# Will this change to a Trainium2 kernel pass its check?

The kernel runs 3 model parts in a row (gemma1b, dsv2, olmo1) on the 8 cores of one Trainium2 chip. It is written with Tile and Bass and kept as a source tree under src/, which a build step joins into one file. The check builds it, runs it in the instruction-level simulator with the race detector on, and compares the outputs with a reference. The source before the change passes.

## The change

~~~diff
--- a/src/gemma1b/finish.py
+++ b/src/gemma1b/finish.py
@@ -1,7 +1,7 @@
 from src.common.consts import Batch
 from src.common.kit import ALU, F32, I32
 from src.common.norms import squares, token_scale
-from src.common.ops import act_copy, tt, turn
+from src.common.ops import act_copy, copy, tt, turn
 from src.gemma1b.config import EACH, KT
 from src.gemma1b.mlp import total
 from src.gemma1b.out import norm_end, norm_room, norm_start, own
@@ -26,21 +26,33 @@
     a = token_scale(k, norm_room(k, g)[0], ready, scale, 2048, bank, ones)
     k.m["yr", g] = k.exchange.gather(sb[f"yr{g}"].bitcast(I32)[:].rearrange("p r a b -> p r (a b)"), src.bitcast(I32)[:].rearrange("p a b -> p (a b)"),
                                       "R p f -> S p R f", after=[a, k.m["y0b", g]])
-def turn_rows(k, g, banks):
-    sb, done, before = k.sb, [], k.m.get("y0 read")
-    k.pe.wait(k.m["y0b", g])
+def _turn(k, n, src, out, banks):
+    done = []
     for b, k0, k1 in ((banks[0], 0, 5), (banks[1], 5, 9)):
         k.pe.wait(k.banks.free[b])
         for kt in range(k0, k1):
-            t = turn(k, k.banks.turn(b, EACH, 128, 128 * (kt - k0)), y0_of(k, g)[:, kt, :], k.c["ident"], mark=kt == k1 - 1)
-        k.act.wait(t, before)
-        e = k.banks.free[b] = act_copy(k, sb["y0_tok"][:, 128 * k0 : 128 * k1], k.banks.turn(b, EACH, 128 * (k1 - k0)))
+            t = turn(k, k.banks.turn(b, n, 128, 128 * (kt - k0)), src[:, kt, :], k.c["ident"], mark=kt == k1 - 1)
+        k.act.wait(t)
+        e = k.banks.free[b] = act_copy(k, out[:, 128 * k0 : 128 * k1], k.banks.turn(b, n, 128 * (k1 - k0)))
         done.append(e)
+    return done
+def spread_rows(k, g):
+    k.pool.wait(k.m["yr", g], k.m["up done", 2])
+    out = k.sb[f"y0_side{g}"][:].rearrange("p k (r t) -> p r k t", r=8)
+    k.m["y0 side", g] = copy(k.pool, out, k.sb[f"yr{g}"][:, :, 0:9, :])
+def turn_all_rows(k, g, banks):
+    k.pe.wait(k.m["y0 side", g])
+    k.act.wait(k.m["up done", 2])
+    done = _turn(k, 128, k.sb[f"y0_side{g}"], k.sb[f"y0_rows{g}"], banks)
+    k.m["rows", f"y0_{g}"] = k.stream.load(k.rows[f"y0_{g}"][:, :], k.sb[f"y0_rows{g}"][:], done)
+def turn_rows(k, g, banks):
+    sb = k.sb
+    k.pe.wait(k.m["y0b", g])
+    done = _turn(k, EACH, y0_of(k, g), sb["y0_tok"], banks)
     k.act.wait(done)
     batch = Batch(k, k.act, f"y0_own{g}")
-    batch.load(k.y0_own[EACH * g : EACH * g + EACH, :], sb["y0_tok"][:])
+    batch.load(k.y0_own[:, :], sb["y0_tok"][:])
     k.m["y0 read"] = batch.mark()
-    k.m.setdefault("y0 own", []).append(k.m["y0 read"])
 def send_rows(k):
-    k.m["rows", "y0"] = k.exchange.gather(k.rows["y0"][:, :, :], k.y0_own[:, :], after=k.m["y0 own"])
+    k.m["rows", "y0_2"] = k.exchange.gather(k.rows["y0_2"][:, :, :], k.y0_own[:, :], after=[k.m["y0 read"]])
 
--- a/src/gemma1b/plan.py
+++ b/src/gemma1b/plan.py
@@ -7,6 +7,7 @@
         ("w_q", [128, 9, 256], BF), ("w_o", [128, 2, 1152], BF),
         *((f"w_{way}{a}", [128, 8, 9, 16 - 8 * a], BF) for way in ("src", "dst") for a in (0, 1)))
     row("B", 0, ("w_gate", [128, KT * FF + PAD], BF), ("w_up", [128, KT * FF + PAD], BF), ("w_down", [128, 7, 1152], BF))
+    row("B", 0, *((f"y0_side{g}", [128, KT, 128], BF) for g in (0, 1)), *((f"y0_rows{g}", [128, 1152], BF) for g in (0, 1)))
     row("C", 22656, ("junk", [128, 3, 1152], BF), ("x48", [48, 1152], BF))
     at = row("D", 0, ("mask", [128, 2, 384], BF), ("cos", [128, 3, 128], BF), ("sin", [128, 3, 128], BF), ("head_gains", [1, 512], BF),
              ("ck", [128, 3, 256], F32), ("sk", [128, 3, 256], F32), ("cq", [128, 2, 256], F32), ("sq", [128, 2, 256], F32),
--- a/src/main.py
+++ b/src/main.py
@@ -19,18 +19,18 @@
     gemma_plan.place(k)
     dsv2_plan.place(k)
     olmo1_plan.place(k)
-    shapes = {"y0": [8, 48, 1152], "y1_0": [128, 8, 256], "y1_1a": [128, 8, 128], "y1_1b": [128, 8, 128], "y2": [48, 8, 256]}
+    shapes = {"y0_0": [128, 1152], "y0_1": [128, 1152], "y0_2": [8, 16, 1152], "y1_0": [128, 8, 256], "y1_1a": [128, 8, 128],
+              "y1_1b": [128, 8, 128], "y2": [48, 8, 256]}
     rows = k.rows = {name: nc.dram_tensor(f"rows_{name}", shape, BF, addr_space="Shared") for name, shape in shapes.items()}
-    k.y0_own = nc.dram_tensor("y0_own", [48, 1152], BF)
+    k.y0_own = nc.dram_tensor("y0_own", [16, 1152], BF)
     done = {}
     with tc.tile_critical(name="all", done=done):
         schedule.run(k)
         done.update(k.finished.done())
     store = lambda out, in_: nc.sync.dma_start(out=out, in_=in_, cond=k.sp_pid == 0, max_dma_last_dim=2304)
-    for g in range(3):
-        for c in (0, 576):
-            out = outs[0][128 * g : 128 * g + 128, c : c + 576].rearrange("(r i) d -> r i d", r=8)
-            store(out, rows["y0"][:, 16 * g : 16 * g + 16, c : c + 576])
+    for g in (0, 1):
+        store(outs[0][128 * g : 128 * g + 128, :], rows[f"y0_{g}"][:, :])
+    store(outs[0][256:384, :], rows["y0_2"].rearrange("r i d -> (r i) d"))
     store(outs[1][0:128, :], rows["y1_0"].rearrange("p r c -> p (r c)"))
     store(outs[2][:, :], rows["y2"].rearrange("p r c -> p (r c)"))
     halves = outs[1][128:256, :].rearrange("p (r i c) -> p i r c", r=8, i=2)
--- a/src/phases/dsv2.py
+++ b/src/phases/dsv2.py
@@ -44,6 +44,7 @@
     attend.turn_probs(k, 0, 1, 3)
     attend.mix(k, 0, 0, 6)
     attend.mix(k, 0, 1, 7)
+    finish.spread_rows(k, 0)
 def second_half(k):
     gemma1b_down(k, 2)
     lift_half(k, 1, (4, 5, 0, 1))
@@ -53,8 +54,9 @@
     attend.scores(k, 1, 1, 5)
     out.send(k, 0, 2)
     mlp.zero_rows(k)
+    finish.spread_rows(k, 1)
     attend.softmax(k, 1, (4, 5))
-    finish.turn_rows(k, 0, (0, 1))
+    finish.turn_all_rows(k, 0, (0, 1))
     finish.start(k, 2, 6)
     finish.end(k, 2, 7)
     attend.turn_probs(k, 1, 0, 2)
@@ -67,5 +69,5 @@
     stream_for_mlp(k, 1)
     second_half(k)
     stream_for_mlp(k, 2)
-    finish.turn_rows(k, 1, (2, 3))
+    finish.turn_all_rows(k, 1, (2, 3))
 
--- a/src/phases/last.py
+++ b/src/phases/last.py
@@ -24,7 +24,7 @@
     project.prepare(k)
     down(0, 0, 1, 2, 3, banks=(5, 6, 7, 5))
     out.send(k, 1, 4)
-    k.m["kT free"] = k.m["up done", 2]
+    k.m["kT free"] = [k.m["up done", 2], k.m["rows", "y0_0"], k.m["rows", "y0_1"]]
     inputs.load_keys(k, 0, k.m["query", 1, 1])
     for i in range(3):
         inputs.load_projection(k, i, k.m["down 1", 2])
@@ -63,7 +63,7 @@
     turn_keys(k, (6, 7), 8, 9, 10, 11)
     inputs.load_values(k, 0, k.m["keys read", 2])
     rows.rows(k, 0, 5)
-    for name in ("y0", "y1_0"):
+    for name in ("y0_0", "y0_1", "y0_2", "y1_0"):
         k.finished.output(k.sp, name)
     attend.scores(k, 0, 96, 4)
     up(2, 3)
~~~

## Review

The change moves the turning of y0 rows for groups 0 and 1 into 128-row tiles in plan row B. Which lines of src/ set or await the marks up done, kT free, y0 read, yr and the rows marks?

~~~text
$ grep -rnE 'up done|kT free|y0 read|"yr"|y0_own|"rows"|f"yr|y0_tok' src
src/olmo1/project.py:38:    dve.wait(k.m["o_qkv"], k.m["o_scale"], k.m["y0 read"])
src/olmo1/out.py:19:    k.m["rows", "y2"] = k.exchange.gather(k.rows["y2"][:, :, :], tok[:], "R p c -> S p R c", after=[a])
src/olmo1/keys.py:12:    lane.wait(t, k.m["kT free"])
src/main.py:24:    k.y0_own = nc.dram_tensor("y0_own", [48, 1152], BF)
src/gemma1b/mlp.py:26:    k.m["up done", g] = t
src/gemma1b/plan.py:20:        at = row("D", at, (f"h_src{g}", [128, KT, EACH], BF), (f"yr_src{g}", [128, KT + 2, EACH], BF))
src/gemma1b/plan.py:21:    at = row("D", at, ("y0_tok", [16, 1152], BF))
src/gemma1b/finish.py:12:    return k.sb[f"yr_src{g}"][:, 0:9, :]
src/gemma1b/finish.py:22:    sb, src = k.sb, k.sb[f"yr_src{g}"]
src/gemma1b/finish.py:27:    k.m["yr", g] = k.exchange.gather(sb[f"yr{g}"].bitcast(I32)[:].rearrange("p r a b -> p r (a b)"), src.bitcast(I32)[:].rearrange("p a b -> p (a b)"),
src/gemma1b/finish.py:30:    sb, done, before = k.sb, [], k.m.get("y0 read")
src/gemma1b/finish.py:37:        e = k.banks.free[b] = act_copy(k, sb["y0_tok"][:, 128 * k0 : 128 * k1], k.banks.turn(b, EACH, 128 * (k1 - k0)))
src/gemma1b/finish.py:40:    batch = Batch(k, k.act, f"y0_own{g}")
src/gemma1b/finish.py:41:    batch.load(k.y0_own[EACH * g : EACH * g + EACH, :], sb["y0_tok"][:])
src/gemma1b/finish.py:42:    k.m["y0 read"] = batch.mark()
src/gemma1b/finish.py:43:    k.m.setdefault("y0 own", []).append(k.m["y0 read"])
src/gemma1b/finish.py:45:    k.m["rows", "y0"] = k.exchange.gather(k.rows["y0"][:, :, :], k.y0_own[:, :], after=k.m["y0 own"])
src/phases/last.py:27:    k.m["kT free"] = k.m["up done", 2]
src/phases/last.py:43:    inputs.load_values(k, 2, k.m["y0 read"])
src/phases/dsv2.py:22:        inputs.load_up(k, "gate", 8, k.m["yr", 1].ready)
src/common/finished.py:8:        lane.wait(self.k.m["rows", name])
src/common/finished.py:15:        rest = [k.sb[n][:] for n in sorted(k.sb.used)] + [b[:] for b in k.banks.f32] + [k.y0_own[:]]
src/dsv2/project.py:6:    return k.sb[f"yr{g}"][:, :, 0:9, :]
src/dsv2/project.py:8:    return k.sb[f"yr{g}"].bitcast(F32)[:].rearrange("p r a b -> p r (a b)")[:, :, 72:88]
src/dsv2/project.py:11:    k.pe.wait(k.m["yr", g], k.m["d_wkv"], k.banks.free[bank])
src/dsv2/project.py:16:    k.dve.wait(t, k.m["yr", g])
src/dsv2/project.py:26:    k.pe.wait(k.m["yr", g], k.m["d_wq"], k.banks.free[bank])
src/dsv2/project.py:30:    k.dve.wait(t, k.m["yr", g])
src/dsv2/rows.py:10:    k.m["rows", name] = k.exchange.gather(k.rows[name][:, :, :], sb["y1_tok"][:, tile, at], "R p c -> S p R c", after=[e])
src/dsv2/plan.py:10:    at = row("D", 43712, *((f"yr{h}", [128, 8, 11, 16], BF) for h in (0, 1)),
src/dsv2/out.py:20:        x = sb[f"yr{g}"][:, :, bass.ds((k.dve_pid * 2 + m) % YT, 1), :]
~~~

In which order do the lines of src/phases/dsv2.py run the start, send, softmax and row turning?

~~~text
$ cat -n src/phases/dsv2.py | sed -n '1,75p'
1	from src.dsv2 import attend, inputs, lift, mlp, out, project
2	from src.gemma1b import finish
3	from src.gemma1b import mlp as g_mlp
4	from src.phases.mlp import gemma1b_down, late_end
5	def queries(k, g, banks):
6	    for part, bank in zip((2, 0, 1), banks):
7	        project.query_tile(k, g, part, bank)
8	    project.rotate_queries(k, g, banks[0])
9	def lift_half(k, g, banks):
10	    a, b, c, d = banks
11	    lift.latent_squares(k, g)
12	    lift.keys(k, g, 0, a)
13	    lift.keys(k, g, 1, b)
14	    lift.latent_scales(k, g, c)
15	    lift.values(k, g, d)
16	    lift.scale_keys(k, g, 0, a)
17	    lift.scale_keys(k, g, 1, b)
18	def stream_for_mlp(k, part):
19	    if part == 0:
20	        inputs.load_up(k, "gate", 0, [k.m["y", 0].ready, k.m["x1", 2], k.m["y_attn", 1]])
21	        inputs.load_up(k, "gate", 4, k.m["y", 1].ready)
22	        inputs.load_up(k, "gate", 8, k.m["yr", 1].ready)
23	    elif part == 1:
24	        inputs.load_tiles(k, "w_o", 0, 16, k.m["kvT", 0].ready)
25	        for name, k0 in (("gate", 12), ("up", 0), ("up", 4), ("up", 8)):
26	            inputs.load_up(k, name, k0)
27	        inputs.load_up(k, "up", 12, k.m["d_mix", 0])
28	    else:
29	        inputs.load_down(k, range(6), k.m["xg", 0])
30	def first_half(k):
31	    project.latents(k, 0, 4)
32	    late_end(k)
33	    project.rotate_keys(k, 0, 5)
34	    queries(k, 0, (5, 6, 7))
35	    g_mlp.late_product(k, 2)
36	    lift_half(k, 0, (4, 5, 2, 3))
37	    project.latents(k, 1, 0)
38	    attend.scores(k, 0, 0, 6)
39	    attend.scores(k, 0, 1, 7)
40	    attend.softmax(k, 0, (6, 7))
41	    project.rotate_keys(k, 1, 1)
42	    queries(k, 1, (5, 0, 1))
43	    attend.turn_probs(k, 0, 0, 2)
44	    attend.turn_probs(k, 0, 1, 3)
45	    attend.mix(k, 0, 0, 6)
46	    attend.mix(k, 0, 1, 7)
47	def second_half(k):
48	    gemma1b_down(k, 2)
49	    lift_half(k, 1, (4, 5, 0, 1))
50	    out.w_o(k, 0, 3)
51	    out.residual(k, 0, 3)
52	    attend.scores(k, 1, 0, 4)
53	    attend.scores(k, 1, 1, 5)
54	    out.send(k, 0, 2)
55	    mlp.zero_rows(k)
56	    attend.softmax(k, 1, (4, 5))
57	    finish.turn_rows(k, 0, (0, 1))
58	    finish.start(k, 2, 6)
59	    finish.end(k, 2, 7)
60	    attend.turn_probs(k, 1, 0, 2)
61	    attend.turn_probs(k, 1, 1, 3)
62	    attend.mix(k, 1, 0, 0)
63	    attend.mix(k, 1, 1, 1)
64	def dsv2_attention(k):
65	    stream_for_mlp(k, 0)
66	    first_half(k)
67	    stream_for_mlp(k, 1)
68	    second_half(k)
69	    stream_for_mlp(k, 2)
70	    finish.turn_rows(k, 1, (2, 3))
~~~

The diff puts spread_rows 0 at the end of first_half; the row turning of group 0 stands in second_half, that of group 1 at the end of dsv2_attention; kT free was only up done 2. Which lines of src/ define the stream loads and the Batch, and in which files?

~~~text
$ grep -rnE 'class |def gather|def load|k\.stream|k\.exchange =' src
src/olmo1/inputs.py:5:def load_keys(k, chunk, after):
src/olmo1/inputs.py:6:    k.m["keys", chunk] = k.stream.load(k.sb["o_keys"][:, chunk % PLACES], _slots(k.ins["olmo1_k_past"], CHUNK * chunk, CHUNK), after)
src/olmo1/inputs.py:7:def load_projection(k, i, after):
src/olmo1/inputs.py:8:    k.m["o_w", i] = k.stream.load(k.sb["o_w"][:, i], tiles(k.ins[f"olmo1_w_{'qkv'[i]}"], 0, 16), after)
src/olmo1/inputs.py:9:def load_values(k, part, after):
src/olmo1/inputs.py:12:    k.m.setdefault("o_v", []).append(k.stream.load(out, _slots(k.ins["olmo1_v_past"], first, count), after))
src/olmo1/inputs.py:13:def load_wo(k, after):
src/olmo1/inputs.py:14:    k.m["o_wo"] = k.stream.load(k.sb["o_wo"][:], tiles(k.ins["olmo1_w_o"], 0, 16), after)
src/gemma1b/inputs.py:12:def load_x(k, *tiles_):
src/gemma1b/inputs.py:18:def load_last_x(k):
src/gemma1b/inputs.py:19:    k.m["x"].append(k.stream.load(k.sb["x_tok"][:, 2, :], k.ins["gemma1b_x"][256:384, :]))
src/gemma1b/inputs.py:22:def load_keys(k):
src/gemma1b/inputs.py:26:def load_qkv(k, name, after=()):
src/gemma1b/inputs.py:27:    k.m[name] = k.stream.load(*_by_row(k, name), after)
src/gemma1b/inputs.py:28:def load_tables(k):
src/gemma1b/inputs.py:33:def load_x48(k):
src/gemma1b/inputs.py:35:    k.m["x48"] = [k.stream.load(x48[16 * g : 16 * g + 16, :], x[bass.ds(k.sp_pid * 16 + 128 * g, 16), :]) for g in range(GROUPS)]
src/gemma1b/inputs.py:36:def load_out(k):
src/gemma1b/inputs.py:37:    k.m["w_o"] = k.stream.load(k.sb["w_o"][:], tiles(k.ins["gemma1b_w_o"], 0, 2))
src/gemma1b/inputs.py:38:def load_up(k, name, part, k0, k1, after=()):
src/gemma1b/inputs.py:41:    k.m.setdefault((name, part), []).append(k.stream.load(out, tiles(k.ins[f"gemma1b_{name}"], k0, k1)[:, :, c0:c1], after))
src/gemma1b/inputs.py:42:def load_down(k, k0, k1, after=()):
src/gemma1b/inputs.py:45:        k.m.setdefault("w_down", []).append(k.stream.load(k.sb["w_down"][:, k0:full, :], tiles(down, k0, full), after))
src/gemma1b/inputs.py:47:        k.m.setdefault("w_down", []).append(k.stream.load(k.sb["w_down"][0:n, 6, :], down[768:864, :], after))
src/gemma1b/inputs.py:51:def load_head_gains(k):
src/gemma1b/inputs.py:56:def load_own(k):
src/gemma1b/inputs.py:63:def load_mask(k):
src/common/finished.py:1:class Finished:
src/common/kit.py:14:class Kit:
src/common/arena.py:5:class Arena:
src/common/banks.py:2:class Banks:
src/common/stream.py:4:class Stream:
src/common/stream.py:8:    def load(self, out, in_, after=(), run=None):
src/common/lanes.py:1:class Mark:
src/common/lanes.py:4:class Lane:
src/common/consts.py:24:class Batch:
src/common/consts.py:27:    def load(self, out, in_):
src/common/consts.py:32:def load_ident(k):
src/common/consts.py:37:def load_gain(k):
src/common/consts.py:41:def load_tables(k):
(57 lines in all)
~~~

The row tensors are in address space Shared. Which lines of lib/concourse handle the address space Shared, in allocation and in the simulator?

~~~text
$ grep -rnE 'addr_space.*Shared|Shared.*addr_space|== "Shared"|shared_dram|shared_hbm' lib/concourse
(library or docs, not printed)
~~~

Where in lib/concourse is collect_shared_hbm_mems defined, so that the set of shared tensors can be read next?

~~~text
$ grep -rnE 'def (collect_shared_hbm_mems|allocate_pair_shared_hbm_mems|_tells_of_shared_hbm)' lib/concourse
(library or docs, not printed)
~~~

The search pointed to lib/concourse/bass_interp_rust.pyi line 1018. Which tensors count as pair shared, and which cores share one backing, according to these lines?

~~~text
$ cat -n lib/concourse/bass_interp_rust.pyi | sed -n '985,1050p'
(library or docs, not printed)
~~~

What does src/common/stream.py do for a load: which queue, which waits, which semaphore, and does it hold a condition on the core?

~~~text
$ cat -n src/common/stream.py | sed -n '1,40p'
1	from src.common.lanes import Mark
2	def tiles(dram, k0, k1, p=128):
3	    return dram[p * k0 : p * k1, :].rearrange("(k p) c -> p k c", p=p)
4	class Stream:
5	    def __init__(self, k, depth=16):
6	        self.k, self.depth, self.count = k, depth, 0
7	        self.ring = [k.tc.alloc_semaphore(f"stream{i}") for i in range(depth)]
8	    def load(self, out, in_, after=(), run=None):
9	        sp = self.k.sp
10	        sp.wait(after)
11	        turn, slot = divmod(self.count, self.depth)
12	        self.count += 1
13	        if turn:
14	            sp.wait(Mark(self.ring[slot], 16 * turn))
15	        sp.eng.dma_start(out=out, in_=in_, **({"max_dma_last_dim": run} if run else {})).then_inc(self.ring[slot], 16)
16	        return Mark(self.ring[slot], 16 * (turn + 1))
~~~

The stub gives cores 2k and 2k+1, within one process and where both are among the core ids handed over, the same arrays for DRAM memories with addr_space Shared, and load in src/common/stream.py issues its DMA on sp with no core condition. Which library lines say how the detector judges two writes of a pair, such as identical bytes or an exemption?

~~~text
$ grep -rnE 'pair.?writ|same bytes|identical (bytes|data|values)|benign|both siblings|[Ss]hared HBM|pair-HBM|pair-shared|both cores of' lib/concourse
(library or docs, not printed)
~~~

Which operation of src/gemma1b/mlp.py does the mark up done come from, and does it follow the last reads of w_gate that lie under the four new tiles?

~~~text
$ cat -n src/gemma1b/mlp.py | sed -n '1,75p'
1	from src.common.kit import ACT, ALU
2	from src.common.ops import act_copy, activate, copy, mm, tt
3	from src.gemma1b.config import EACH, FF, HIDDEN, KT
4	def up_tile(k, g, j, banks):
5	    sb, pe, (h0, size), slot = k.sb, k.pe, HIDDEN[j], j % 2
6	    for w, bank in zip(("w_gate", "w_up"), banks):
7	        pe.wait(k.m["hT", g], k.m[w, int(j > 3)], k.m["pad"], k.banks.free[bank])
8	        for kt in range(KT):
9	            t = mm(k, k.banks.acc(bank, 128, 128), sb[w][:, FF * kt + h0 : FF * kt + h0 + 128], sb[f"hT{g}"][:, :, kt, :],
10	                   kt == 0, kt == KT - 1, mark=kt == KT - 1)
11	        if w == "w_gate":
12	            k.act.wait(t, k.m.get(("act1 free", slot)))
13	            a = k.banks.free[bank] = activate(k, sb["act1"][0:size, slot, :], k.banks.acc(bank, size, 128), ACT.Gelu_apprx_tanh)
14	    k.dve.wait(a, t)
15	    e = tt(k.dve, sb[f"hid{g}"][0:size, j, :], sb["act1"][0:size, slot, :], k.banks.acc(banks[1], size, 128), ALU.mult)
16	    k.banks.free[banks[1]] = k.m["act1 free", slot] = k.m["hid", g, j] = e
17	def late_tile(k, g, j, banks):
18	    sb, (h0, size) = k.sb, HIDDEN[j]
19	    for w, bank, out in (("w_gate", banks[0], sb["gate2"]), ("w_up", banks[1], sb[f"hid{g}"])):
20	        k.pe.wait(k.m["hT", g], k.banks.free[bank])
21	        for kt in range(KT):
22	            t = mm(k, k.banks.acc(bank, 128, 128), sb[w][:, FF * kt + h0 : FF * kt + h0 + 128], sb[f"hT{g}"][:, :, kt, :],
23	                   kt == 0, kt == KT - 1, mark=kt == KT - 1)
24	        k.dve.wait(t)
25	        k.m["late", g] = k.banks.free[bank] = copy(k.dve, out[0:size, j, :], k.banks.acc(bank, size, 128))
26	    k.m["up done", g] = t
27	LATE = ((slice(0, 128), slice(0, 6)), (slice(0, HIDDEN[-1][1]), slice(6, 7)))
28	def late_gelu(k, g):
29	    k.act.wait(k.m["late", g])
30	    for rows, tiles in LATE:
31	        k.m["late gelu"] = activate(k, k.sb["gate2"][rows, tiles, :], k.sb["gate2"][rows, tiles, :], ACT.Gelu_apprx_tanh)
32	def late_product(k, g):
33	    sb = k.sb
34	    k.dve.wait(k.m["late gelu"])
35	    for rows, tiles in LATE:
36	        hid = sb[f"hid{g}"][rows, tiles, :]
37	        e = tt(k.dve, hid, sb["gate2"][rows, tiles, :], hid, ALU.mult)
38	    for j in range(len(HIDDEN)):
39	        k.m["hid", g, j] = e
40	def down_part(k, g, c, bank, on_act):
41	    sb, pe = k.sb, k.pe
42	    y = k.banks.acc(bank, 128, 384).rearrange("p (m s t) -> p m s t", m=3, s=8)
43	    pe.wait(k.m["w_down"], k.banks.free[bank])
44	    for m in range(3 * c, 3 * c + 3):
45	        for j, (_, size) in enumerate(HIDDEN):
46	            pe.wait(k.m["hid", g, j])
47	            t = mm(k, k.banks.acc(bank, 128, 128, 128 * (m - 3 * c)), sb["w_down"][0:size, j, 128 * m : 128 * m + 128], sb[f"hid{g}"][0:size, j, :],
48	                   j == 0, j == 6, mark=j == 6)
49	    lane = k.act if on_act else k.dve
50	    lane.wait(t)
51	    out = sb[f"y_src{g}"][:, :, 3 * c : 3 * c + 3, :].rearrange("p s m t -> p m s t")
52	    e = k.banks.free[bank] = act_copy(k, out, y) if on_act else copy(k.dve, out, y)
53	    k.m["y part", g, c] = e
54	    if c == 2:
55	        k.m["down 1", g] = t
56	        k.m["y", g] = k.exchange.scatter(sb[f"y_dst{g}"][:], sb[f"y_src{g}"][:], "R p S k t -> S p R k t", after=[k.m["y part", g, i] for i in range(3)])
57	def total(k, g, bank):
58	    y = k.banks.acc(bank, 128, KT * EACH)
59	    k.pe.wait(k.m["y", g], k.banks.free[bank])
60	    for r in range(8):
61	        t = mm(k, y, k.c["ident"], k.sb[f"y_dst{g}"][:, r, :, :], r == 0, r == 7, mark=r == 7)
62	    return y.rearrange("p (k t) -> p k t", k=KT), t
~~~

The search for pair writes pointed to lib/concourse/bass_interp.py near line 875 and lines 1701 to 1790. What does the replay at those later lines do with a plain write of the sibling that carries no pair number?

~~~text
$ cat -n lib/concourse/bass_interp.py | sed -n '1698,1777p'
(library or docs, not printed)
~~~

The mirror record from line 1699 holds the sibling's access with no data field, so equal bytes are not visible in it; line 1782 describes its replay. Which detector method receives a plain local write there?

~~~text
$ cat -n lib/concourse/bass_interp.py | sed -n '1776,1812p'
(library or docs, not printed)
~~~

up_tile in src/gemma1b/mlp.py sets no up done, late_tile line 26 does. Do the lines of src/phases/mlp.py put every late tile of group 2 before the first spread_rows?

~~~text
$ cat -n src/phases/mlp.py | sed -n '1,70p'
1	from src.common import act_tables
2	from src.dsv2 import fold
3	from src.dsv2 import inputs as d_inputs
4	from src.gemma1b import attend, finish, inputs, mlp, out
5	UP = ((0, 2), (1, 3))
6	def stream_for_dsv2(k):
7	    inputs.load_up(k, "w_up", 1, 0, 9, k.m["hT", 0])
8	    d_inputs.load_kv(k)
9	    d_inputs.load_tiles(k, "w_lift", 0, 4)
10	    inputs.load_down(k, 0, 3)
11	    inputs.load_down(k, 3, 7)
12	    d_inputs.load_tiles(k, "w_q", 0, 16, [k.m["head scale", "q", 1], k.m["xo"]])
13	def gemma1b_down(k, g, banks=(0, 1, 2)):
14	    for c in range(3):
15	        mlp.down_part(k, g, c, banks[c], c == 1)
16	def beside_up(k, n):
17	    return {
18	        0: [lambda: attend.turn_probs(k, 1, 4), lambda: attend.mix(k, 1, 5)],
19	        1: [lambda: out.partial(k, 1, ((6, 0, 5, False), (7, 5, 4, True)))],
20	        2: [lambda: fold.turn_tables(k, 4)],
21	        9: [lambda: out.late_residual(k, 0, 4, 5)],
22	        11: [lambda: out.late_residual(k, 1, 4, 5)],
23	        12: [lambda: out.late_residual(k, 2, 4, 5)],
24	        13: [lambda: out.late_residual(k, 3, 4, 5)],
25	    }.get(n, []) + {
26	        7: [lambda: fold.fold_tile(k, "wkv", 0), lambda: fold.fold_tile(k, "wkv", 1)],
27	        8: [lambda: fold.fold_tile(k, "wkv", 2), lambda: fold.fold_tile(k, "wkv", 3)],
28	        9: [lambda: fold.fold_tile(k, "wkv", 4), lambda: fold.fold_lift(k, 0)],
29	        10: [lambda: fold.fold_tile(k, "wkv", 5), lambda: fold.fold_lift(k, 1)],
30	        11: [lambda: fold.fold_tile(k, "wkv", 6), lambda: fold.fold_lift(k, 2)],
31	        12: [lambda: fold.fold_tile(k, "wkv", 7), lambda: fold.fold_lift(k, 3)],
32	        13: [lambda: fold.fold_tile(k, "wkv", 8)],
33	    }.get(n, [])
34	def late(k, j):
35	    mlp.late_tile(k, 2, j, UP[j % 2])
36	def gemma1b_mlp(k):
37	    for n, (g, j) in enumerate([(g, j) for js in (range(4), range(4, 7)) for g in (0, 1) for j in js]):
38	        mlp.up_tile(k, g, j, UP[j % 2])
39	        for step in beside_up(k, n):
40	            step()
41	    act_tables.use(k, "exp")
42	    d_inputs.pad(k, [k.m["x1", 2], k.m["y_attn", 1]])
43	    for n, bank in enumerate((4, 5, 6, 7, 4, 5)):
44	        mlp.down_part(k, n // 3, n % 3, bank, n % 3 == 1)
45	        if n > 2:
46	            fold.fold_tile(k, "wq", n - 3)
47	    d_inputs.zero_down(k)
48	    late(k, 0)
49	    finish.start(k, 0, 7)
50	    fold.fold_tile(k, "wq", 3)
51	    finish.end(k, 0, 4)
52	    late(k, 1)
53	    finish.send(k, 0, 5)
54	    fold.fold_tile(k, "wq", 4)
55	    late(k, 2)
56	    finish.start(k, 1, 6)
57	    fold.fold_tile(k, "wq", 5)
58	    finish.end(k, 1, 7)
59	    fold.fold_tile(k, "wq", 6)
60	    late(k, 3)
61	    finish.send(k, 1, 4)
62	    for j in (7, 8):
63	        fold.fold_tile(k, "wq", j)
64	def late_end(k):
65	    act_tables.use(k, "gelu")
66	    for j in (4, 5, 6):
67	        late(k, j)
68	    mlp.late_gelu(k, 2)
69	    act_tables.use(k, "exp")
~~~

The replay lines hand a plain sibling write without a pair number to handle_sibling_access as a write, and src/phases/mlp.py lines 66 and 67 put late tiles 4 to 6 before spread_rows. The internals of that method were not visible. Does the detector report the two unordered local writes of a pair to rows_y0_0?

## Verdict

1. The change replaces the y0 gather for groups 0 and 1 by a local copy of yr, a turn, and a stream load on every core into rows_y0_0 and rows_y0_1.
2. Region B: the new tiles lie over w_gate. spread_rows waits on up done 2 (mlp.py line 26), which late_end sets after tiles 4 to 6, before the first spread. keys.py line 12 waits on kT free, which now includes both row loads.
3. Order: the new waits point to earlier work on the lines read; no cycle was found.
4. The heaviest risk: main.py line 23 (line 24 after the change) makes these tensors Shared. The stub read from line 1018 on gives cores 2k and 2k+1 the same array, within one process and where both are among the core ids handed over.
5. stream.py line 15 has no core condition, so both cores write the same bytes, each counted on its own semaphore, with no order between them.
6. Before, a gather of the exchange wrote the y0 rows. A local DMA likely has no pair write number and is replayed as a sibling write. Equal values do not order it.
7. The detector's internals remain open, but a data race is the likely outcome.

Forecast: data race.

## The check

~~~text
tile_stack_gemma1b_dsv2_olmo1.py: 47 modules, 1874 lines
E   concourse.bass_interp.WorkerRaceCondition: Worker process crashed during simulation: 1 (exit code 1), 2 (exit code 1), 3 (exit code 1), 4 (exit code 1), 5 (exit code 1), 6 (exit code 1), 7 (exit code 1), 8 (exit code 1)
E   Worker 1 raised bass_rust.RaceCondition: Serialization hazard (Pool instruction with Q7 core 0 writing SBUF partitions 64-79 then Pool instruction with Q7 core 4 writing SBUF partitions 64-79): the earlier instruction is Pool instruction #54 and engine Pool is only synchronized with Pool instructions through #53 when the current instruction issues; two Q7 cores both reading, or both writing, the same 16 SBUF partitions at the same time can corrupt data and hang the Pool engine (seen on trn2 hardware). Make the Pool engine wait for the earlier instruction's completion before it issues the current one.
E   Earlier instruction:
E   I-1566 :  PL Memset wait:S[lane_pool]>=27 out=[dt.bfloat16@timed_kernel/d_down_162_set+796672:[[12288, 64], [1, 2048]]] mode=Const constant=0  update:S[lane_pool]++1 layer=timed_kernel
E   Current instruction:
E   I-2128 :  PL TensorCopy wait:S[lane_pe]>=145 out=[dt.bfloat16@timed_kernel/y0_side0_107_set:[[1152, 128], [16, 8], [128, 9], [1, 16]]] in=[dt.bfloat16@timed_kernel/yr0_167_set:[[1408, 128], [176, 8], [1, 144]]]  update:S[lane_pool]++1 layer=timed_kernel
E   (The other workers' errors are in this exception's `raised`, and on stderr.)
1 failed
~~~

## Finding the cause

The output names a serialization hazard on Pool between the d_down memset and the y0_side0 copy, not the pair writes that the verdict weighed most. Which lines of src/ issue work on Pool, and which of them wait on pool.last?

~~~text
$ grep -rnE 'pool|gpsimd' src
src/olmo1/project.py:11:    k.pool.wait(k.pool.last)
src/olmo1/project.py:12:    k.m["ones_f"] = k.pool.done(k.nc.gpsimd.memset(sb.tiny("ones_f", [128, 1], F32)[:], 1.0))
src/gemma1b/inputs.py:50:        k.m["pad"] = k.pool.done(k.nc.gpsimd.memset(k.sb[name][:, KT * FF : KT * FF + PAD], 0.0))
src/gemma1b/inputs.py:57:    c, own = Batch(k, k.pool, "gemma_own"), bass.ds(k.pool_pid % 2, 1)
src/gemma1b/inputs.py:64:    c, own, mask = Batch(k, k.pool, "gemma_mask"), bass.ds(k.pool_pid % 2, 1), inline(k, "gemma_mask", masks())
src/gemma1b/finish.py:40:    k.pool.wait(k.m["yr", g], k.m["up done", 2])
src/gemma1b/finish.py:42:    k.m["y0 side", g] = copy(k.pool, out, k.sb[f"yr{g}"][:, :, 0:9, :])
src/gemma1b/qkv.py:44:    sb, dve, pool, n = k.sb, k.dve, k.pool, _rows(what, i)
src/gemma1b/qkv.py:52:    pool.wait(a, k.m.get(("kr free", slot)))
src/gemma1b/qkv.py:53:    tt(pool, kr[:, 0:128], t1[:, 0:128], t2[:, 128:256], ALU.subtract)
src/gemma1b/qkv.py:54:    k.m["t free", slot] = k.m["kr", what, i] = tt(pool, kr[:, 128:256], t1[:, 128:256], t2[:, 0:128], ALU.add)
src/gemma1b/out.py:2:from src.common.norms import over_tiles, over_tokens, pooled_end, pooled_start, squares, token_scale
src/gemma1b/out.py:90:        k.m["late scale"] = pooled_start(k, sb["nsq"][:, :, cols], sq, total, D, bank)
src/gemma1b/out.py:92:        scale, t = pooled_end(k, sb["n_total"][:], k.m["late scale"], bank)
src/gemma1b/out.py:96:        k.m["late scale"] = pooled_start(k, norm_room(k, 2)[0], k.m["x1 sq", 2], sb["n_total"][:], D, bank)
src/gemma1b/out.py:98:        scale, t = pooled_end(k, sb["n_total"][:], k.m["late scale"], bank)
src/phases/last.py:85:    k.pool.wait(k.exchange.all_read)
src/schedule.py:10:    k.finished.output(k.pool, "y1_1b")
src/schedule.py:11:    k.pool.wait(k.exchange.all_read)
src/common/finished.py:4:        self.lanes = (k.pe, k.act, k.dve, k.pool, k.sp)
src/common/kit.py:21:        self.pool = Lane(tc, nc.gpsimd, "pool")
src/common/kit.py:33:        self.sp_pid, self.pool_pid = nc.sync.partition_id(), nc.gpsimd.partition_id()
src/common/consts.py:43:    table, batch = k.sb.tiny("tables", [128, len(parts), 128], BF), Batch(k, k.pool, "tables")
src/common/consts.py:50:        k.m[name] = k.pool.done(nc.gpsimd.memset(sb.tiny(name, [128, 128], BF)[:], value))
src/common/consts.py:51:    nc.gpsimd.memset(sb.tiny("minus_half", [128, 1], F32)[:], -0.5)
src/common/consts.py:52:    k.m["eps"] = k.pool.done(nc.gpsimd.memset(sb.tiny("eps", [128, 1], F32)[:], 1e-6))
src/common/consts.py:60:    batch, at = Batch(k, k.pool, "consts2"), 0
src/common/exchange.py:9:        pool = self.k.pool
src/common/exchange.py:10:        pool.wait(after)
src/common/exchange.py:13:        trigger = pool.eng.remote_dma_broadcast_einops(out, in_, remote_sem=arrived, local_sem=read, **word)
src/common/exchange.py:15:        mark.read = Mark(read, pool.eng.remote_dma_broadcast_local_sem_inc)
src/common/exchange.py:22:            self.k.m["prime_src"] = self.k.pool.done(self.k.nc.gpsimd.memset(sb.tiny("prime_src", [128, 2], F32)[:], 0.0))
src/common/norms.py:24:def pooled_start(k, sq, ready, total, dim, bank):
src/common/norms.py:32:    k.pool.wait(a, k.m["eps"])
src/common/norms.py:33:    return tt(k.pool, total, total, k.sb["minus_half"][0:n, :], ALU.pow)
src/common/norms.py:34:def pooled_end(k, total, ready, bank):
src/dsv2/inputs.py:7:    batch = Batch(k, k.pool, "dsv2_small")
src/dsv2/inputs.py:23:    k.pool.wait(after)
src/dsv2/inputs.py:25:        k.m["d_pad"] = k.pool.done(k.nc.gpsimd.memset(k.sb[name][:, 16 * FF : 16 * FF + PAD], 0.0))
src/dsv2/inputs.py:28:        k.pool.wait(k.pool.last)
(47 lines in all)
~~~

Does copy in src/common/ops.py record the instruction through done, so that the lane's last mark is it?

~~~text
$ cat -n src/common/ops.py | sed -n '1,50p'
1	from src.common.kit import ACT, X
2	def mm(k, out, lhsT, rhs, start, stop, mark=False):
3	    inst = k.nc.tensor.matmul(out, lhsT=lhsT, rhs=rhs, start=start, stop=stop)
4	    return k.pe.done(inst) if mark else None
5	def turn(k, out, in_, ident, mark=False):
6	    inst = k.nc.tensor.transpose(out, in_, ident)
7	    return k.pe.done(inst) if mark else None
8	def activate(k, out, in_, func, scale=1.0, bias=None, accum=None):
9	    kw = {} if bias is None else {"bias": bias}
10	    return k.act.done(k.nc.scalar.activation(out, in_, func, scale=scale, accum_out=accum, **kw))
11	def act_copy(k, out, in_, scale=1.0):
12	    return activate(k, out, in_, ACT.Copy, scale=scale)
13	def tt(lane, out, a, b, op):
14	    return lane.done(lane.eng.tensor_tensor(out=out, in0=a, in1=b, op=op))
15	def ts(lane, out, a, s1, op0, s2=None, op1=None):
16	    if op1 is None:
17	        return lane.done(lane.eng.tensor_scalar(out=out, in0=a, scalar1=s1, scalar2=None, op0=op0))
18	    return lane.done(lane.eng.tensor_scalar(out=out, in0=a, scalar1=s1, scalar2=s2, op0=op0, op1=op1))
19	def stt(lane, out, a, s, b, op0, op1):
20	    return lane.done(lane.eng.scalar_tensor_tensor(out=out, in0=a, scalar=s, in1=b, op0=op0, op1=op1))
21	def rsqrt(k, out, log, a, scale, eps):
22	    t = activate(k, log, a, ACT.Ln, scale=scale, bias=eps)
23	    k.act.wait(t)
24	    return activate(k, out, log, ACT.Exp, scale=-0.5)
25	def copy(lane, out, a):
26	    return lane.done(lane.eng.tensor_copy(out=out, in_=a))
27	def rowmax(k, out, a):
28	    return k.dve.done(k.nc.vector.reduce_max(out=out, in_=a, axis=X))
~~~

Do the workers in check.log agree on one race, or does some line there name rows_y0_0 or another instruction?

~~~text
$ grep -rnE 'RaceCondition|rows_y0|hazard|Earlier instruction|Current instruction|  I-[0-9]+ :' check.log
30:bass_rust.RaceCondition: Serialization hazard (Pool instruction with Q7 core 0 writing SBUF partitions 64-79 then Pool instruction with Q7 core 4 writing SBUF partitions 64-79): the earlier instruction is Pool instruction #54 and engine Pool is only synchronized with Pool instructions through #53 when the current in
48:bass_rust.RaceCondition: Serialization hazard (Pool instruction with Q7 core 0 writing SBUF partitions 64-79 then Pool instruction with Q7 core 4 writing SBUF partitions 64-79): the earlier instruction is Pool instruction #54 and engine Pool is only synchronized with Pool instructions through #53 when the current in
66:bass_rust.RaceCondition: Serialization hazard (Pool instruction with Q7 core 0 writing SBUF partitions 64-79 then Pool instruction with Q7 core 4 writing SBUF partitions 64-79): the earlier instruction is Pool instruction #54 and engine Pool is only synchronized with Pool instructions through #53 when the current in
84:bass_rust.RaceCondition: Serialization hazard (Pool instruction with Q7 core 0 writing SBUF partitions 64-79 then Pool instruction with Q7 core 4 writing SBUF partitions 64-79): the earlier instruction is Pool instruction #54 and engine Pool is only synchronized with Pool instructions through #53 when the current in
102:bass_rust.RaceCondition: Serialization hazard (Pool instruction with Q7 core 0 writing SBUF partitions 64-79 then Pool instruction with Q7 core 4 writing SBUF partitions 64-79): the earlier instruction is Pool instruction #54 and engine Pool is only synchronized with Pool instructions through #53 when the current i
120:bass_rust.RaceCondition: Serialization hazard (Pool instruction with Q7 core 0 writing SBUF partitions 64-79 then Pool instruction with Q7 core 4 writing SBUF partitions 64-79): the earlier instruction is Pool instruction #54 and engine Pool is only synchronized with Pool instructions through #53 when the current i
138:bass_rust.RaceCondition: Serialization hazard (Pool instruction with Q7 core 0 writing SBUF partitions 64-79 then Pool instruction with Q7 core 4 writing SBUF partitions 64-79): the earlier instruction is Pool instruction #54 and engine Pool is only synchronized with Pool instructions through #53 when the current i
156:bass_rust.RaceCondition: Serialization hazard (Pool instruction with Q7 core 0 writing SBUF partitions 64-79 then Pool instruction with Q7 core 4 writing SBUF partitions 64-79): the earlier instruction is Pool instruction #54 and engine Pool is only synchronized with Pool instructions through #53 when the current i
174:E   concourse.bass_interp.WorkerRaceCondition: Worker process crashed during simulation: 1 (exit code 1), 2 (exit code 1), 3 (exit code 1), 4 (exit code 1), 5 (exit code 1), 6 (exit code 1), 7 (exit code 1), 8 (exit code 1)
[cut]
~~~

The eight reports listed from check.log show the same Pool hazard text with instruction 54; worker 1 names the d_down memset and the y0_side0 copy, and copy calls lane.done. The earlier list was cut within src/dsv2, after line 28 of src/dsv2/inputs.py. Which lines of src/dsv2 issue work on Pool?

~~~text
$ grep -rnE 'pool|gpsimd|pooled' src/dsv2
src/dsv2/inputs.py:7:    batch = Batch(k, k.pool, "dsv2_small")
src/dsv2/inputs.py:23:    k.pool.wait(after)
src/dsv2/inputs.py:25:        k.m["d_pad"] = k.pool.done(k.nc.gpsimd.memset(k.sb[name][:, 16 * FF : 16 * FF + PAD], 0.0))
src/dsv2/inputs.py:28:        k.pool.wait(k.pool.last)
src/dsv2/inputs.py:29:        k.m["d_down zeros"] = k.pool.done(k.nc.gpsimd.memset(k.sb["d_down"][rows, 5, :], 0.0))
src/dsv2/mlp.py:14:            k.pool.wait(k.pool.last)
src/dsv2/mlp.py:15:            k.m["d_zeros"] = k.pool.done(k.nc.gpsimd.memset(k.sb[f"d_hid{g}"][rows, 5, :], 0.0))
src/dsv2/fold.py:29:    k.pool.wait(k.m["dsv2_small"])
src/dsv2/fold.py:32:            k.m["wide"] = copy(k.pool, _wide(k)[:, at, i], k.sb[f"d_{name}"][:, i, :].unsqueeze(1).to_broadcast([128, 4, 32]))
src/dsv2/out.py:44:    k.pool.wait(a, k.pool.last)
src/dsv2/out.py:45:    k.m["x2_scale", g] = tt(k.pool, scale[:], total[:], sb["minus_half"][:], ALU.pow)
~~~

In what order do the lines of src/dsv2/inputs.py wait and clear d_down, and is its last memset recorded through done?

~~~text
$ cat -n src/dsv2/inputs.py | sed -n '18,50p'
18	def load_up(k, name, k0, after=()):
19	    k1 = k0 + 4
20	    out = k.sb[f"d_{name}"][:, FF * k0 : FF * k1].rearrange("p (k c) -> p k c", c=FF)
21	    k.m.setdefault(f"d_{name}", []).append(k.stream.load(out, tiles(k.ins[f"dsv2_w_{name}"], k0, k1), after))
22	def pad(k, after):
23	    k.pool.wait(after)
24	    for name in ("d_gate", "d_up"):
25	        k.m["d_pad"] = k.pool.done(k.nc.gpsimd.memset(k.sb[name][:, 16 * FF : 16 * FF + PAD], 0.0))
26	def zero_down(k):
27	    for rows in (slice(32, 64), slice(64, 128)):
28	        k.pool.wait(k.pool.last)
29	        k.m["d_down zeros"] = k.pool.done(k.nc.gpsimd.memset(k.sb["d_down"][rows, 5, :], 0.0))
30	def load_down(k, hidden, after):
31	    for j in hidden:
32	        rows = 128 if j < 5 else HIDDEN[5][1]
33	        src = k.ins["dsv2_w_down"][128 * j : 128 * j + rows, :]
34	        k.m.setdefault("d_down", []).append(k.stream.load(k.sb["d_down"][0:rows, j, :], src, [after, k.m["folded"], k.m["d_down zeros"]], run=1024))
~~~

Which lines of src/ define zero_rows?

~~~text
$ grep -rnE 'def zero_rows|zero_rows|def _zero|memset' src
src/olmo1/project.py:12:    k.m["ones_f"] = k.pool.done(k.nc.gpsimd.memset(sb.tiny("ones_f", [128, 1], F32)[:], 1.0))
src/gemma1b/inputs.py:50:        k.m["pad"] = k.pool.done(k.nc.gpsimd.memset(k.sb[name][:, KT * FF : KT * FF + PAD], 0.0))
src/phases/dsv2.py:56:    mlp.zero_rows(k)
src/common/consts.py:50:        k.m[name] = k.pool.done(nc.gpsimd.memset(sb.tiny(name, [128, 128], BF)[:], value))
src/common/consts.py:51:    nc.gpsimd.memset(sb.tiny("minus_half", [128, 1], F32)[:], -0.5)
src/common/consts.py:52:    k.m["eps"] = k.pool.done(nc.gpsimd.memset(sb.tiny("eps", [128, 1], F32)[:], 1e-6))
src/common/exchange.py:22:            self.k.m["prime_src"] = self.k.pool.done(self.k.nc.gpsimd.memset(sb.tiny("prime_src", [128, 2], F32)[:], 0.0))
src/dsv2/inputs.py:25:        k.m["d_pad"] = k.pool.done(k.nc.gpsimd.memset(k.sb[name][:, 16 * FF : 16 * FF + PAD], 0.0))
src/dsv2/inputs.py:29:        k.m["d_down zeros"] = k.pool.done(k.nc.gpsimd.memset(k.sb["d_down"][rows, 5, :], 0.0))
src/dsv2/mlp.py:11:def zero_rows(k):
src/dsv2/mlp.py:15:            k.m["d_zeros"] = k.pool.done(k.nc.gpsimd.memset(k.sb[f"d_hid{g}"][rows, 5, :], 0.0))
~~~

Which lines of src/common name Pool?

~~~text
$ grep -rnE 'pool|gpsimd' src/common
src/common/finished.py:4:        self.lanes = (k.pe, k.act, k.dve, k.pool, k.sp)
src/common/kit.py:21:        self.pool = Lane(tc, nc.gpsimd, "pool")
src/common/kit.py:33:        self.sp_pid, self.pool_pid = nc.sync.partition_id(), nc.gpsimd.partition_id()
src/common/consts.py:43:    table, batch = k.sb.tiny("tables", [128, len(parts), 128], BF), Batch(k, k.pool, "tables")
src/common/consts.py:50:        k.m[name] = k.pool.done(nc.gpsimd.memset(sb.tiny(name, [128, 128], BF)[:], value))
src/common/consts.py:51:    nc.gpsimd.memset(sb.tiny("minus_half", [128, 1], F32)[:], -0.5)
src/common/consts.py:52:    k.m["eps"] = k.pool.done(nc.gpsimd.memset(sb.tiny("eps", [128, 1], F32)[:], 1e-6))
src/common/consts.py:60:    batch, at = Batch(k, k.pool, "consts2"), 0
src/common/exchange.py:9:        pool = self.k.pool
src/common/exchange.py:10:        pool.wait(after)
src/common/exchange.py:13:        trigger = pool.eng.remote_dma_broadcast_einops(out, in_, remote_sem=arrived, local_sem=read, **word)
src/common/exchange.py:15:        mark.read = Mark(read, pool.eng.remote_dma_broadcast_local_sem_inc)
src/common/exchange.py:22:            self.k.m["prime_src"] = self.k.pool.done(self.k.nc.gpsimd.memset(sb.tiny("prime_src", [128, 2], F32)[:], 0.0))
src/common/norms.py:24:def pooled_start(k, sq, ready, total, dim, bank):
src/common/norms.py:32:    k.pool.wait(a, k.m["eps"])
src/common/norms.py:33:    return tt(k.pool, total, total, k.sb["minus_half"][0:n, :], ALU.pow)
src/common/norms.py:34:def pooled_end(k, total, ready, bank):
~~~

Lines 14, 28 and 44 of the src/dsv2 files showed Pool work that waits on pool.last first; zero_down records both memsets through done. Line 40 of src/gemma1b/finish.py has no such wait. Does that wait clear the named hazard, and is the pair write reported afterwards?

The message names Pool instruction 54, the memset of d_down on partitions 64 to 127 (src/dsv2/inputs.py lines 26 to 29), and the TensorCopy into y0_side0. The Q7 cores split the two instructions differently: Q7 core 0 writes partitions 64 to 79 in the memset and Q7 core 4 writes them in the copy. When the copy issues, Pool is synchronized with its own instructions through 53 only. Other Pool instructions wait on pool.last, as at src/dsv2/inputs.py line 28, src/dsv2/mlp.py line 14 and src/dsv2/out.py line 44. The new spread_rows, at src/gemma1b/finish.py line 40, waits for yr and up done 2 but not for pool.last, so the added copy set the hazard off.

~~~diff
--- a/src/gemma1b/finish.py
+++ b/src/gemma1b/finish.py
@@ -37,7 +37,7 @@
         done.append(e)
     return done
 def spread_rows(k, g):
-    k.pool.wait(k.m["yr", g], k.m["up done", 2])
+    k.pool.wait(k.pool.last, k.m["yr", g], k.m["up done", 2])
     out = k.sb[f"y0_side{g}"][:].rearrange("p k (r t) -> p r k t", r=8)
     k.m["y0 side", g] = copy(k.pool, out, k.sb[f"yr{g}"][:, :, 0:9, :])
 def turn_all_rows(k, g, banks):
~~~

The serialization hazard between the memset and the copy should disappear, because Pool then waits for instruction 54. The kernel likely passes; the open risk is a race report for the two cores of a pair, which write the same bytes of the Shared tensors rows_y0_0 and rows_y0_1.

~~~text
tile_stack_gemma1b_dsv2_olmo1.py: 47 modules, 1874 lines
E   concourse.bass_interp.WorkerRaceCondition: Worker process crashed during simulation: 2 (exit code 1), 3 (exit code 1), 4 (exit code 1), 8 (exit code 1)
E   Worker 2 raised bass_rust.RaceCondition: Multi-core race on rows_y0_0: prior op issued by core 0, current op issued by core 1 (detected on core 1)
E   WRITE(rows_y0_0) without proper synchronization with prior op WRITE(rows_y0_0) that updates core 0 sem 121 to 32, but this WRITE only waited on core 0 sem 121 >= 16. The current op is SDMA packets on HWDGE queue of SP (qSPDynamicHW) engines 0,1,2,3,4,5,6,7,8,9,10,11,12,13,14,15 (#31 on engine 0).
E   Prior Instruction I-2369 :  SP DMACopy wait:S[stream15]>=16 out=[dt.bfloat16@rows_y0_0_set:[[1152, 128], [1, 1152]]] in=[dt.bfloat16@timed_kernel/y0_rows0_109_set:[[1152, 128], [1, 1152]]] queue=qSPDynamicHW mode=Copy oob_is_err=True cce_op=AluOpType.bypass single_packet=False ant_dge_precooked=True  update:S[stream15]+=16 layer=timed_kernel
E   Current Instruction I-2369 :  SP DMACopy wait:S[stream15]>=16 out=[dt.bfloat16@rows_y0_0_set:[[1152, 128], [1, 1152]]] in=[dt.bfloat16@timed_kernel/y0_rows0_109_set:[[1152, 128], [1, 1152]]] queue=qSPDynamicHW mode=Copy oob_is_err=True cce_op=AluOpType.bypass single_packet=False ant_dge_precooked=True  update:S[stream15]+=16 layer=timed_kernel
E   Prior WRITE AP: PhysicalAccessPattern(ap=[[1152, 128], [1, 1152]], offset=0, dtype=dt.bfloat16, dynamic_ap_info=None, memref='rows_y0_0', memsetref='rows_y0_0_set', shape_register=None, bass_ap=None)
E   Current WRITE AP: PhysicalAccessPattern(ap=[[1152, 128], [1, 1152]], offset=0, dtype=dt.bfloat16, dynamic_ap_info=None, memref='rows_y0_0', memsetref='rows_y0_0_set', shape_register=None, bass_ap=None)
E   Shadow view of prior WRITE:1239
E   Shadow view of current WRITE:1239
E   Prior Instruction Traceback:
E     File "test_sim_stack_gemma1b_dsv2_olmo1.py", line 1161, in test_tile_stack_gemma1b_dsv2_olmo1
E       _rtest()
E     File "test_sim_stack_gemma1b_dsv2_olmo1.py", line 867, in test_tile_stack_gemma1b_dsv2_olmo1
E       _ret = tile_stack_gemma1b_dsv2_olmo1_kernel(tc, ins, outs)
E     File "src/main.py:28, in tile_stack_gemma1b_dsv2_olmo1_kernel
E       schedule__run(k)
E     File "src/schedule.py:6, in schedule__run
E       phases_dsv2__dsv2_attention(k)
E     File "src/phases/dsv2.py:70, in phases_dsv2__dsv2_attention
E       phases_dsv2__second_half(k)
E     File "src/phases/dsv2.py:59, in phases_dsv2__second_half
E       gemma1b_finish__turn_all_rows(k, 0, (0, 1))
E     File "src/gemma1b/finish.py:47, in gemma1b_finish__turn_all_rows
E       k.m["rows", f"y0_{g}"] = k.stream.load(k.rows[f"y0_{g}"][:, :], k.sb[f"y0_rows{g}"][:], done)
E     File "src/common/stream.py:15, in load
E       sp.eng.dma_start(out=out, in_=in_, **({"max_dma_last_dim": run} if run else {})).then_inc(self.ring[slot], 16)
E   Current Instruction Traceback:
E     File "test_sim_stack_gemma1b_dsv2_olmo1.py", line 1161, in test_tile_stack_gemma1b_dsv2_olmo1
E       _rtest()
E     File "test_sim_stack_gemma1b_dsv2_olmo1.py", line 867, in test_tile_stack_gemma1b_dsv2_olmo1
E       _ret = tile_stack_gemma1b_dsv2_olmo1_kernel(tc, ins, outs)
E     File "src/main.py:28, in tile_stack_gemma1b_dsv2_olmo1_kernel
E       schedule__run(k)
E     File "src/schedule.py:6, in schedule__run
E       phases_dsv2__dsv2_attention(k)
E     File "src/phases/dsv2.py:70, in phases_dsv2__dsv2_attention
E       phases_dsv2__second_half(k)
E     File "src/phases/dsv2.py:59, in phases_dsv2__second_half
E       gemma1b_finish__turn_all_rows(k, 0, (0, 1))
E     File "src/gemma1b/finish.py:47, in gemma1b_finish__turn_all_rows
...
E     File "src/common/stream.py:15, in load
E       sp.eng.dma_start(out=out, in_=in_, **({"max_dma_last_dim": run} if run else {})).then_inc(self.ring[slot], 16)
E   caused by RuntimeError: in instruction I-2369: OpDebugInfo(OpDebugInfoData { op_name: None, tensorizer_id: None, filename: Some("tile_stack_gemma1b_dsv2_olmo1.py"), lineno: Some(143), bass_funcname: Some("common_stream__Stream.load"), kernel_name: Some("test_tile_stack_gemma1b_dsv2_olmo1:timed_kernel"), 
E   (The other workers' errors are in this exception's `raised`, and on stderr.)
1 failed
~~~

The result answered that the named Pool hazard is gone, and that the detector then reports the two SP writes of cores 0 and 1 to the Shared tensor rows_y0_0. Which value does addr_space take by default in the dram_tensor definition of the library?

~~~text
$ grep -rnE 'addr_space: |addr_space="Local"|addr_space=' lib/concourse/bass.py
(nothing)
~~~

What do lines 22 to 36 of src/main.py hold now, where the row tensors are declared and where core 0 stores them?

~~~text
$ cat -n src/main.py | sed -n '20,40p'
20	    dsv2_plan.place(k)
21	    olmo1_plan.place(k)
22	    shapes = {"y0_0": [128, 1152], "y0_1": [128, 1152], "y0_2": [8, 16, 1152], "y1_0": [128, 8, 256], "y1_1a": [128, 8, 128],
23	              "y1_1b": [128, 8, 128], "y2": [48, 8, 256]}
24	    rows = k.rows = {name: nc.dram_tensor(f"rows_{name}", shape, BF, addr_space="Shared") for name, shape in shapes.items()}
25	    k.y0_own = nc.dram_tensor("y0_own", [16, 1152], BF)
26	    done = {}
27	    with tc.tile_critical(name="all", done=done):
28	        schedule.run(k)
29	        done.update(k.finished.done())
30	    store = lambda out, in_: nc.sync.dma_start(out=out, in_=in_, cond=k.sp_pid == 0, max_dma_last_dim=2304)
31	    for g in (0, 1):
32	        store(outs[0][128 * g : 128 * g + 128, :], rows[f"y0_{g}"][:, :])
33	    store(outs[0][256:384, :], rows["y0_2"].rearrange("r i d -> (r i) d"))
34	    store(outs[1][0:128, :], rows["y1_0"].rearrange("p r c -> p (r c)"))
35	    store(outs[2][:, :], rows["y2"].rearrange("p r c -> p (r c)"))
36	    halves = outs[1][128:256, :].rearrange("p (r i c) -> p i r c", r=8, i=2)
37	    for i, name in enumerate(("y1_1a", "y1_1b")):
38	        store(halves[:, i], rows[name][:, :, :])
~~~

The search in lib/concourse/bass.py found no line with a default. Lines 24 and 25 of src/main.py show the Shared row tensors and y0_own without that argument. Does a declaration like that of y0_own for the two locally written tensors end the report on rows_y0_0?

The message names two writes of rows_y0_0 by instruction I-2369, one by core 0 and one by core 1, without order. Each core issues this DMA on SP through src/common/stream.py line 15, from turn_all_rows in src/gemma1b/finish.py line 47. Line 24 of src/main.py declares the tensor with addr_space Shared, so cores 0 and 1 write one memory. The prior write raises core 0's semaphore 121 to 32, but core 1's write only waited on core 0's semaphore 121 at 16. The change set this off by turning the gathered y0 into a local write on each core, while src/main.py lines 22 to 24 kept Shared. Only core 0 stores the rows (line 30), so a private tensor for y0_0 and y0_1 suffices.

~~~diff
--- a/src/main.py
+++ b/src/main.py
@@ -21,7 +21,8 @@
     olmo1_plan.place(k)
     shapes = {"y0_0": [128, 1152], "y0_1": [128, 1152], "y0_2": [8, 16, 1152], "y1_0": [128, 8, 256], "y1_1a": [128, 8, 128],
               "y1_1b": [128, 8, 128], "y2": [48, 8, 256]}
-    rows = k.rows = {name: nc.dram_tensor(f"rows_{name}", shape, BF, addr_space="Shared") for name, shape in shapes.items()}
+    private = ("y0_0", "y0_1")
+    rows = k.rows = {name: nc.dram_tensor(f"rows_{name}", shape, BF, **({} if name in private else {"addr_space": "Shared"})) for name, shape in shapes.items()}
     k.y0_own = nc.dram_tensor("y0_own", [16, 1152], BF)
     done = {}
     with tc.tile_critical(name="all", done=done):
~~~

The report on rows_y0_0 should end, because each core then writes a tensor of its own and core 0 stores its own copy. The kernel likely passes with right values; no other hazard was found on the lines that were read.

~~~text
tile_stack_gemma1b_dsv2_olmo1.py: 47 modules, 1875 lines
Relative error of output 0 in the simulator: 5.175e-03
Relative error of output 1 in the simulator: 6.809e-03
Relative error of output 2 in the simulator: 7.753e-03
1 passed
~~~

The fix was run again with one part left out at a time (lines of the changed kernel):
- src/gemma1b/finish.py:40: needed; without it: E   concourse.bass_interp.WorkerRaceCondition: Worker process crashed during simulation: 1 (exit code 1), 2 (exit code 1), 3 (exit code 1), 4 (exit code 1), 5 (exit code 1), 6 (exit code 1), 7 (exit c
- src/main.py:24: needed; without it: E   concourse.bass_interp.WorkerRaceCondition: Worker process crashed during simulation: 1 (exit code 1), 2 (exit code 1), 5 (exit code 1), 6 (exit code 1), 7 (exit code 1), 8 (exit code 1)

## Why

The change brought in two faults. `spread_rows` in `src/gemma1b/finish.py` issued a Pool copy into `y0_side0` without waiting on `pool.last`; the first run reported a serialization hazard with the Pool memset of `d_down`, and with that wait added the second run no longer printed it. `turn_all_rows` had each core write `rows_y0_0` by its own SP DMA while `src/main.py` declared it Shared; the second run reported unordered writes by cores 0 and 1. With `rows_y0_0` and `rows_y0_1` private the kernel passed; with either cure left out it failed.

The forecast of a data race held. The first try slipped in expecting a likely pass: its patch ordered only the Pool copy and left the pair's writes unordered.

In these runs, Shared row tensors filled by `exchange.gather` held, a Shared one written by each core's own unordered DMA failed, and private ones written by each core's own DMA held.

Read before the verdict: src/phases/dsv2.py:1-75, lib/concourse/bass_interp_rust.pyi:985-1050, src/common/stream.py:1-40, src/gemma1b/mlp.py:1-75, lib/concourse/bass_interp.py:1698-1777, lib/concourse/bass_interp.py:1776-1812, src/phases/mlp.py:1-70.
